# Will this change to a Trainium2 kernel pass its check?

The kernel runs 3 model parts in a row (tinystar, lstm, stablelm) on the 8 cores of one Trainium2 chip. It is written with Tile and Bass and kept as a source tree under src/, which a build step joins into one file. The check builds it, runs it in the instruction-level simulator with the race detector on, and compares the outputs with a reference. The source before the change passes.

## The change

~~~diff
--- a/src/common/norm.py
+++ b/src/common/norm.py
@@ -1,6 +1,7 @@
+from src.common import transpose
+from src.common.arena import Span
 from src.common.kit import ACT, ALU, BF16, F32
-from src.common.arena import Span
-P, STATS, AGGR = 128, 6, 2
+P, STATS = 128, 6
 def spans(prefix, width, first, last):
     return [
         Span(f"{prefix}_stats", [P, 8, STATS], F32, first, last),
@@ -18,12 +19,15 @@
     nc.gpsimd.tensor_tensor(out=mom[:, 2:3], in0=mom[:, 1:2], in1=k.consts.minus_half[:], op=ALU.pow)
     nc.vector.tensor_scalar(out=unit[:], in0=x, scalar1=mom[:, 0:1], scalar2=mom[:, 2:3], op0=ALU.subtract, op1=ALU.mult)
     return unit
-def gain_bias(k, out, ps, gain, bias, n, source=lambda i: i):
-    nc = k.nc
-    for i in range(n):
-        s = source(i)
+def turned(k, prefix, unit, out, gain, bias, blocks, spread=False):
+    nc, halves = k.nc, [k.arena.bank(f"{prefix}_norm", [P, blocks // 2, P], BF16, nth=n) for n in range(2)]
+    for i in range(blocks):
+        transpose.block(k, halves[i % 2][:, i // 2, :], unit, i, blocks if spread else 1)
+    for i in range(out.shape[1]):
+        src, g, b = halves[i % 2][:, i % blocks // 2, :], gain[:, i : i + 1], bias[:, i : i + 1]
         if i % 2:
-            nc.scalar.activation(out=out[:, i, :], in_=ps[:, s * P : (s + 1) * P], func=ACT.Identity, scale=gain[:, i : i + 1], bias=bias[:, i : i + 1])
-            continue
-        k.mark = nc.vector.tensor_scalar(out=out[:, i, :], in0=ps[:, s * P : (s + 1) * P], scalar1=gain[:, i : i + 1], scalar2=bias[:, i : i + 1], op0=ALU.mult, op1=ALU.add)
+            nc.scalar.activation(out=out[:, i, :], in_=src, func=ACT.Identity, scale=g, bias=b)
+        else:
+            nc.vector.tensor_scalar(out=out[:, i, :], in0=src, scalar1=g, scalar2=b, op0=ALU.mult, op1=ALU.add)
+    return out
 
--- a/src/common/transpose.py
+++ b/src/common/transpose.py
@@ -1,8 +1,8 @@
 P = 128
+def block(k, out, src, i, step=1):
+    view = src[:].rearrange("p (f n) -> p n f", n=step)[:, i, :] if step > 1 else src[:, i * P : (i + 1) * P]
+    k.nc.tensor.transpose(out, view, k.consts.ident[:])
 def blocks(k, out, src, n):
     for i in range(n):
-        k.nc.tensor.transpose(out[:, i * P : (i + 1) * P], src[:, i * P : (i + 1) * P], k.consts.ident[:])
-def spread_blocks(k, out, src, n):
-    for i in range(n):
-        k.nc.tensor.transpose(out[:, i * P : (i + 1) * P], src[:].rearrange("p (f n) -> p n f", n=n)[:, i, :], k.consts.ident[:])
+        block(k, out[:, i * P : (i + 1) * P], src, i)
 
--- a/src/schedule.py
+++ b/src/schedule.py
@@ -29,10 +29,14 @@
     with k.exchange.session({f"kv{i}": k.arena.tile(f"t_kv_all{i}")[:] for i in range(LAYERS)}):
         for layer in range(LAYERS):
             hT = t_qkv.normed(k, layer, 0, x_in if layer == 0 else None)
-            every = t_qkv.keys_values(k, layer, hT)
+            if layer == 0:
+                t_load.blanks(k)
+            with by_hand(k, "PE"):
+                every = t_qkv.keys_values(k, layer, hT)
+                qz, out = t_qkv.queries(k, layer, hT)
+                warm.products(k, WARM_EXCHANGE, 1)
             if layer == 0:
                 t_load.mask(k)
-                t_load.blanks(k)
             k.stream.hold(every)
             for part in ("o", "up", "down")[layer == 0 :]:
                 t_load.weights(k, layer, part)
@@ -43,8 +47,6 @@
                 l_load.input_weight(k)
             else:
                 l_load.weights(k)
-            qz, out = t_qkv.queries(k, layer, hT)
-            warm.products(k, WARM_EXCHANGE, 1, out)
             keys, values = t_qkv.spread(k, every)
             mixT = attend.attend(k, qz, keys, values)
             out = t_project.attention_out(k, layer, mixT)
--- a/src/stablelm/plan.py
+++ b/src/stablelm/plan.py
@@ -3,7 +3,7 @@
 from src.common.kit import BF16, CORES, F32
 from src.stablelm.config import CHUNK, CHUNKS, HALF, HEAD, HI, K, LO, LOADS, OWN, OWN_WIDTH, P, PAST, ROT, SCORES, SEQS, TURNS
 PARAM_ROWS = 2 * K
-BANKS = {"s_params": (6,), "s_norm": (6,), "s_qkv": (4,), "s_qT": (6,), "s_scores": (7,), "s_soft": (4,), "s_pT": (7,), "s_new": (6,), "s_values": (4,), "s_out": (4,)}
+BANKS = {"s_params": (6,), "s_norm": (6, 7), "s_qkv": (4,), "s_qT": (6,), "s_scores": (7,), "s_soft": (4,), "s_pT": (7,), "s_new": (6,), "s_values": (4,), "s_out": (4,)}
 def spans():
     out = norm.spans("s", HALF, "l2", "l2") + params.spans("s", PARAM_ROWS, "hand", "hand", "l2")
     out += [
--- a/src/stablelm/qkv.py
+++ b/src/stablelm/qkv.py
@@ -1,15 +1,10 @@
-from src.common import norm, transpose
-from src.common.kit import BF16
+from src.common import norm
 from src.stablelm.config import EPS, HALF, K, KHALF, OWN_WIDTH, P
 CUTS = ((0, 512), (512, 3 * OWN_WIDTH))
 def normed(k):
-    a = k.arena
+    a, p = k.arena, k.params["s"]
     unit = norm.centre(k, "s", a.tile("s_x")[:].rearrange("p c f -> p (c f)"), HALF, EPS, 512)
-    ps = a.bank("s_norm", [P, HALF], BF16)
-    transpose.blocks(k, ps, unit, KHALF)
-    hT, p = a.tile("s_hT"), k.params["s"]
-    norm.gain_bias(k, hT, ps, p.col("g_a"), p.col("b_a"), K, lambda i: i % KHALF)
-    return hT
+    return norm.turned(k, "s", unit, a.tile("s_hT"), p.col("g_a"), p.col("b_a"), KHALF)
 def start(k):
     ps, bias = k.arena.bank("s_qkv", [P, 3 * OWN_WIDTH]), k.arena.tile("s_b_qkv")
     for lo, hi in CUTS:
--- a/src/tinystar/load.py
+++ b/src/tinystar/load.py
@@ -15,7 +15,8 @@
     x_in = a.tile("t_x_in")
     view = k.ins["tinystar_x"].rearrange("(i c j) d -> i c j d", i=BLOCKS, c=CORES)
     for i in range(BLOCKS):
-        nc.scalar.dma_start(out=x_in[RUN * i : RUN * (i + 1), :], in_=view[i, bass.ds(k.pid_act, 1), :, :].rearrange("c j d -> (c j) d"))
+        queue, pid = (nc.sync, k.pid) if i % 2 else (nc.scalar, k.pid_act)
+        queue.dma_start(out=x_in[RUN * i : RUN * (i + 1), :], in_=view[i, bass.ds(pid, 1), :, :].rearrange("c j d -> (c j) d"))
     nc.gpsimd.tensor_copy(a.tile("t_x")[:], x_in[:])
     return x_in
 def vectors(k):
--- a/src/tinystar/plan.py
+++ b/src/tinystar/plan.py
@@ -7,8 +7,8 @@
 FIRST, LAST, END = "t0.norm", "t1.down", "hand"
 PARAM_ROWS = LAYERS * KW + LAYERS * KH + LAYERS
 BANKS = {
-    "t_params": (7,), "t_norm": (7, 5), "t_q": (0,), "t_kv": (2,), "t_vT": (3,), "t_scores": tuple(range(6)), "t_small": (6, 7),
-    "t_out": (0,), "t_up": (0, 1, 2, 3), "t_rows": (6,), "t_y0": (5,), "warm": (4, 6, 7),
+    "t_params": (7,), "t_norm": (5, 4), "t_q": (0,), "t_kv": (2,), "t_vT": (3,), "t_scores": tuple(range(6)), "t_small": (6, 7),
+    "t_out": (0,), "t_up": (0, 1, 2, 3), "t_rows": (6,), "t_y0": (5,), "warm": (3, 6, 7),
 }
 def spans():
     a, z = "setup", LAST
--- a/src/tinystar/qkv.py
+++ b/src/tinystar/qkv.py
@@ -1,14 +1,10 @@
-from src.common import norm, transpose
+from src.common import norm
 from src.common.kit import ALU, BF16, F32
 from src.tinystar.config import BLOCKS, CHUNKS, EPS, HEAD, KW, NORM_CHUNK, P, RUN, WIDTH
 def normed(k, layer, which, x=None):
-    a = k.arena
+    a, cols = k.arena, k.arena.tile("t_norms")
     unit = norm.centre(k, "t", (x or a.tile("t_x"))[:], WIDTH, EPS, NORM_CHUNK)
-    ps = a.bank("t_norm", [P, WIDTH], BF16, nth=which)
-    transpose.spread_blocks(k, ps, unit, KW)
-    hT, cols = a.fresh("t_hT"), a.tile("t_norms")
-    norm.gain_bias(k, hT, ps, cols[:, 2 * which, layer], cols[:, 2 * which + 1, layer], KW)
-    return hT
+    return norm.turned(k, "t", unit, a.fresh("t_hT"), cols[:, 2 * which, layer], cols[:, 2 * which + 1, layer], KW, spread=True)
 def keys_values(k, layer, hT):
     nc, a = k.nc, k.arena
     w = k.stream.take(f"kv{layer}")
~~~

## Review

The diff moves queries and warm.products inside a by_hand(k, "PE") block in src/schedule.py and moves t_load.blanks ahead of keys_values. That hunk comes first: where is by_hand imported from, what is WARM_EXCHANGE, and which calls stand before and after the block?

~~~text
$ cat -n src/schedule.py | sed -n '1,80p'
1	from src.common import consts, stream, warm
2	from src.common.arena import Arena
3	from src.common.exchange import Exchange
4	from src.common.order import by_hand
5	from src.common.stream import Stream
6	from src.lstm import load as l_load, plan as l_plan, project as l_project, start as l_start, step as l_step
7	from src.lstm.config import PAIR, PARTS, STEPS
8	from src.stablelm import inputs as s_inputs, load as s_load, plan as s_plan, project as s_project, qkv as s_qkv, rope, score, soft, value
9	from src.stablelm.config import CHUNKS, HELD, K as K_BLOCKS, LOADS, SCORES, TURNS, VALUES
10	from src.tinystar import attend, ffn, finish, load as t_load, plan as t_plan, project as t_project, qkv as t_qkv
11	from src.tinystar.config import LAYERS, P, RUN
12	STAGES = ["setup"] + [f"t{i}.{s}" for i in range(LAYERS) for s in ("norm", "qkv", "attend", "proj", "up", "down")]
13	STAGES += ["hand"] + [f"l{s}" for s in range(STEPS)] + ["end"]
14	def all_spans():
15	    return consts.spans("setup", "end") + warm.spans("setup", "l2") + stream.spans("setup", RING_LAST) + t_plan.spans() + l_plan.spans() + s_plan.spans()
16	RING_LAST = {i: "t1.proj" for i in range(2, 6)} | {i: "t1.up" for i in range(6, 12)} | {i: "t1.down" for i in (0, 1, 12, 13, 14, 15)}
17	WARM_NORM, WARM_EXCHANGE = 12, 12
18	def flat(tile, lead):
19	    names = " ".join("abc"[: len(tile.shape) - lead])
20	    return tile[:].rearrange(f"p r {names} -> p r ({names})") if len(tile.shape) > 3 else tile[:]
21	def tinystar(k, ahead):
22	    x_in = t_load.tokens(k)
23	    t_load.norms(k)
24	    t_load.weights(k, 0, "kv")
25	    k.stream.hold(x_in[P - RUN :])
26	    t_load.weights(k, 0, "q")
27	    t_load.weights(k, 0, "o")
28	    t_load.vectors(k)
29	    with k.exchange.session({f"kv{i}": k.arena.tile(f"t_kv_all{i}")[:] for i in range(LAYERS)}):
30	        for layer in range(LAYERS):
31	            hT = t_qkv.normed(k, layer, 0, x_in if layer == 0 else None)
32	            every = t_qkv.keys_values(k, layer, hT)
33	            if layer == 0:
34	                t_load.mask(k)
35	                t_load.blanks(k)
36	            k.stream.hold(every)
37	            for part in ("o", "up", "down")[layer == 0 :]:
38	                t_load.weights(k, layer, part)
39	            if layer == 0:
40	                for part in ("kv", "q"):
41	                    t_load.weights(k, 1, part)
42	                s_load.weights(k)
43	                l_load.input_weight(k)
44	            else:
45	                l_load.weights(k)
46	            qz, out = t_qkv.queries(k, layer, hT)
47	            warm.products(k, WARM_EXCHANGE, 1, out)
48	            keys, values = t_qkv.spread(k, every)
49	            mixT = attend.attend(k, qz, keys, values)
50	            out = t_project.attention_out(k, layer, mixT)
51	            warm.products(k, WARM_NORM, 0, out)
52	            hT = t_qkv.normed(k, layer, 1)
53	            ffn.mlp(k, layer, hT, WARM_NORM if layer + 1 < LAYERS else 0)
54	            if layer == 1:
55	                ahead.loads("down", None)
56	    return finish.rounded(k)
57	def lstm(k, y0, y0T, between):
58	    slots = {n: flat(k.arena.tile(f"l_xT{n[1]}"), 2) for n in ("x1", "x2")}
59	    slots |= {f"state{s}": k.arena.tile(f"l_state{s}")[:] for s in range(1, STEPS + 1)}
60	    slots |= {"x3": k.arena.tile("s_x")[:], "mixT": flat(k.arena.tile("s_mixT_all"), 2)}
61	    slots |= {"y0": finish.buffer(k), "y2": s_project.buffer(k)} | {f"y1{n}": l_project.buffer(k, n) for n in range(len(PARTS))}
62	    with k.exchange.session(slots), by_hand(k, "PE", "DVE", "ACT", "POOL"):
63	        l_start.inputs(k, y0T)
64	        warm.products(k, WARM_EXCHANGE, 2)
65	        twice = l_start.state(k)
66	        l_start.own_block(k)
67	        between.turns("hand")
68	        states, banks = [k.arena.tile("l_state0")[:]], l_step.input_parts(k, 0)
69	        for s in range(STEPS):
70	            if s == 2:
71	                l_project.step_rows(k, 1, states[2])
72	                s_inputs.gather(k)
73	            l_step.state_part(k, s, banks, states[s])
74	            mine, twice = l_step.cell(k, s, banks, twice)
75	            states.append(l_step.spread(k, s, mine))
76	            between.sends(s, y0)
77	            between.loads(s, slots["x3"] if s == HELD else None)
78	            if s not in (0, 2):
79	                l_project.step_rows(k, s - 1, states[s])
80	            between.first(s)
~~~

Those lines show by_hand coming from src/common/order, blanks and mask formerly following keys_values, and queries following the weight loads; by_hand itself was not shown. A search for names: which files define by_hand, products, session, bank, fresh and hold?

~~~text
$ grep -rnE 'def (by_hand|products|session|bank|fresh|hold|blanks|mask|queries|keys_values|turned|gain_bias|spread_blocks|tokens|take|tile|share)\b|\.mark\b|gain_bias|spread_blocks|by_hand|_norm"|pid' src
src/tinystar/grid.py:7:def tokens(i):
src/tinystar/plan.py:10:    "t_params": (7,), "t_norm": (7, 5), "t_q": (0,), "t_kv": (2,), "t_vT": (3,), "t_scores": tuple(range(6)), "t_small": (6, 7),
src/tinystar/attend.py:2:from src.common.order import by_hand
src/tinystar/attend.py:25:    with by_hand(k, "PE", "DVE", "ACT", "POOL"):
src/tinystar/load.py:13:def tokens(k):
src/tinystar/load.py:18:        nc.scalar.dma_start(out=x_in[RUN * i : RUN * (i + 1), :], in_=view[i, bass.ds(k.pid_act, 1), :, :].rearrange("c j d -> (c j) d"))
src/tinystar/load.py:30:def mask(k):
src/tinystar/load.py:33:    nc.sync.dma_start(out=a.tile("t_core")[:], in_=table[bass.ds(k.pid, 1), :].rearrange("o p -> p o"))
src/tinystar/load.py:37:def blanks(k):
src/tinystar/qkv.py:7:    ps = a.bank("t_norm", [P, WIDTH], BF16, nth=which)
src/tinystar/qkv.py:8:    transpose.spread_blocks(k, ps, unit, KW)
src/tinystar/qkv.py:10:    norm.gain_bias(k, hT, ps, cols[:, 2 * which, layer], cols[:, 2 * which + 1, layer], KW)
src/tinystar/qkv.py:12:def keys_values(k, layer, hT):
src/tinystar/qkv.py:22:def queries(k, layer, hT):
src/schedule.py:4:from src.common.order import by_hand
src/schedule.py:62:    with k.exchange.session(slots), by_hand(k, "PE", "DVE", "ACT", "POOL"):
src/common/transpose.py:5:def spread_blocks(k, out, src, n):
src/common/norm.py:21:def gain_bias(k, out, ps, gain, bias, n, source=lambda i: i):
src/common/norm.py:28:        k.mark = nc.vector.tensor_scalar(out=out[:, i, :], in0=ps[:, s * P : (s + 1) * P], scalar1=gain[:, i : i + 1], scalar2=bias[:, i : i + 1], op0=ALU.mult, op1=ALU.add)
src/common/warm.py:8:def products(k, count, place, behind=None):
src/common/kit.py:17:        self.pid, self.pid_act = tc.nc.sync.partition_id(), tc.nc.scalar.partition_id()
src/common/arena.py:50:    def tile(self, name):
src/common/arena.py:55:    def fresh(self, name, shape=None, dtype=None):
src/common/arena.py:62:    def bank(self, name, shape, dtype=mybir.dt.float32, nth=0):
src/common/stream.py:15:    def hold(self, arrived):
src/common/stream.py:34:    def take(self, name):
src/common/order.py:3:def by_hand(k, *names):
src/common/exchange.py:12:    def session(self, slots):
src/common/exchange.py:30:                self.cc.remote_dma(place(rank), mine, remote_sem=sem, pid=first.pnc, routing_id=first.rid, dma_engine_mask=mask)
src/lstm/load.py:6:    tile, mine = k.arena.tile(f"l_{name}"), bass.ds(k.pid, 1)
src/lstm/load.py:11:    a, s, mine = k.arena, k.stream, bass.ds(k.pid, 1)
src/stablelm/score.py:30:    def products(chunk):
src/stablelm/inputs.py:7:    src = every.rearrange("p (c b) f -> p c (b f)", b=blocks)[:, bass.ds(k.pid % (CORES // blocks), 1), :]
src/stablelm/plan.py:6:BANKS = {"s_params": (6,), "s_norm": (6,), "s_qkv": (4,), "s_qT": (6,), "s_scores": (7,), "s_soft": (4,), "s_pT": (7,), "s_new": (6,), "s_values": (4,), "s_out": (4,)}
src/stablelm/value.py:27:    def products(chunk):
src/stablelm/qkv.py:8:    ps = a.bank("s_norm", [P, HALF], BF16)
src/stablelm/qkv.py:11:    norm.gain_bias(k, hT, ps, p.col("g_a"), p.col("b_a"), K, lambda i: i % KHALF)
src/stablelm/qkv.py:18:def products(k, ps, hT, blocks):
~~~

The search placed by_hand at src/common/order.py:3, bank at src/common/arena.py:62, products at src/common/warm.py:8, and k.mark in src/common/norm.py:28 only. The diff rewrites normed in src/tinystar/qkv.py and pulls queries forward. What do keys_values, queries and spread in that file read and write, and on which engines?

~~~text
$ cat -n src/tinystar/qkv.py | sed -n '1,60p'
1	from src.common import norm, transpose
2	from src.common.kit import ALU, BF16, F32
3	from src.tinystar.config import BLOCKS, CHUNKS, EPS, HEAD, KW, NORM_CHUNK, P, RUN, WIDTH
4	def normed(k, layer, which, x=None):
5	    a = k.arena
6	    unit = norm.centre(k, "t", (x or a.tile("t_x"))[:], WIDTH, EPS, NORM_CHUNK)
7	    ps = a.bank("t_norm", [P, WIDTH], BF16, nth=which)
8	    transpose.spread_blocks(k, ps, unit, KW)
9	    hT, cols = a.fresh("t_hT"), a.tile("t_norms")
10	    norm.gain_bias(k, hT, ps, cols[:, 2 * which, layer], cols[:, 2 * which + 1, layer], KW)
11	    return hT
12	def keys_values(k, layer, hT):
13	    nc, a = k.nc, k.arena
14	    w = k.stream.take(f"kv{layer}")
15	    ps = a.bank("t_kv", [P, P])
16	    for i in range(KW):
17	        for n in range(2):
18	            nc.tensor.matmul(ps[n * HEAD : (n + 1) * HEAD, :], lhsT=w[:, n, i, :], rhs=hT[:, i, :], start=i == 0, stop=i == KW - 1)
19	    mine = a.fresh("t_kv")
20	    nc.vector.tensor_scalar(out=mine[:], in0=ps[:], scalar1=k.params["t"].col("b_kv", layer, 1), scalar2=None, op0=ALU.add)
21	    return k.exchange.gather(f"kv{layer}", mine[:])
22	def queries(k, layer, hT):
23	    nc, a = k.nc, k.arena
24	    w = [k.stream.take(f"q{layer}{half}") for half in range(2)]
25	    ps = a.bank("t_q", [P, KW, P])
26	    for n in range(KW):
27	        for i in range(KW):
28	            out = nc.tensor.matmul(ps[:, n, :], lhsT=w[i // 3][:, i % 3, n * P : (n + 1) * P], rhs=hT[:, i, :], start=i == 0, stop=i == KW - 1)
29	    qz, bias = a.tile("t_qz"), k.params["t"].col("b_q", layer * KW, KW)
30	    for h in range(2):
31	        rows = slice(h * HEAD, (h + 1) * HEAD)
32	        for lo, hi in ((0, 4), (4, KW)):
33	            spread = bias[rows, lo:hi].unsqueeze(2).to_broadcast([HEAD, hi - lo, P])
34	            nc.vector.tensor_tensor(out=qz[rows, lo:hi, h, :], in0=ps[rows, lo:hi, :], in1=spread, op=ALU.add)
35	    return qz, out
36	def spread(k, every):
37	    nc, a = k.nc, k.arena
38	    keys, vT, values = a.fresh("t_keys"), a.fresh("t_vT"), a.tile("t_values")
39	    order = lambda t: t.rearrange("p i c (r j) -> p i (c r) j", j=RUN)
40	    src = every.rearrange("p r (i j) -> p i r j", j=RUN)
41	    nc.vector.tensor_copy(order(keys[0:HEAD]), src[0:HEAD])
42	    nc.scalar.copy(out=order(keys[HEAD:P]), in_=src[0:HEAD])
43	    nc.gpsimd.tensor_copy(order(vT[HEAD:P]), src[HEAD:P])
44	    ps = a.bank("t_vT", [P, BLOCKS, CHUNKS, HEAD], BF16)
45	    for i in range(BLOCKS):
46	        for c in range(CHUNKS):
47	            nc.tensor.transpose(ps[:, i, c, :], vT[HEAD:P, i, c, :], k.consts.ident[HEAD:P, HEAD:P])
48	    nc.vector.tensor_copy(values[:, :, :, 0:HEAD], ps[:])
49	    return keys, values
~~~

The search placed by_hand at src/common/order.py:3, and the diff wraps keys_values, queries and warm.products in it for PE alone. What does by_hand do for the engines it names?

~~~text
$ cat -n src/common/order.py | sed -n '1,40p'
1	from concourse import mybir
2	ENGINES = {"PE": mybir.EngineType.PE, "DVE": mybir.EngineType.DVE, "ACT": mybir.EngineType.Activation, "POOL": mybir.EngineType.Pool, "SP": mybir.EngineType.SP}
3	def by_hand(k, *names):
4	    return k.tc.manual_schedule(engines={ENGINES[n] for n in names})
5	def behind(k, later, earlier, why):
6	    info = mybir.DependencyInfo(mybir.DependencyClass.NoSync, mybir.DependencyReason.DATA)
7	    one = lambda x: x if hasattr(x, "name") else x.ins
8	    k.tc.add_manual_dep(one(later), one(earlier).name, info, reason=why)
~~~

Line 34 of src/tinystar/qkv.py writes t_qz with DVE from the t_q bank, line 28 fills that bank with PE matmuls, and by_hand opens Tile's manual_schedule for the named engines. The diff splits the t_x_in transfers and moves blanks. In src/tinystar/load.py, what does blanks write, and on which engine?

~~~text
$ cat -n src/tinystar/load.py | sed -n '1,50p'
1	import numpy as np
2	import concourse.bass as bass
3	from src.common.kit import ALU, BF16, CORES, F32
4	from src.common.params import Params
5	from src.tinystar import peak
6	from src.tinystar.config import BLOCKS, CHUNKS, DOWN_ROWS, HEAD, HIDDEN, KH, KW, LAYERS, MASKED, P, RUN, UP_COLS, WIDTH
7	NORMS = ("g_a", "b_a", "g_m", "b_m")
8	def norms(k):
9	    raw, cols = k.arena.tile("t_norms_in"), k.arena.tile("t_norms")
10	    for i, name in enumerate(NORMS):
11	        k.nc.sync.dma_start(out=raw[:, i], in_=k.ins[f"tinystar_{name}"].rearrange("l (p k) -> p l k", p=P))
12	    k.nc.scalar.copy(out=cols[:], in_=raw[:])
13	def tokens(k):
14	    a, nc = k.arena, k.nc
15	    x_in = a.tile("t_x_in")
16	    view = k.ins["tinystar_x"].rearrange("(i c j) d -> i c j d", i=BLOCKS, c=CORES)
17	    for i in range(BLOCKS):
18	        nc.scalar.dma_start(out=x_in[RUN * i : RUN * (i + 1), :], in_=view[i, bass.ds(k.pid_act, 1), :, :].rearrange("c j d -> (c j) d"))
19	    nc.gpsimd.tensor_copy(a.tile("t_x")[:], x_in[:])
20	    return x_in
21	def vectors(k):
22	    rows = lambda name: k.ins[f"tinystar_{name}"].rearrange("l (n p) -> (l n) p", p=P)
23	    entries = [("b_q", LAYERS * KW, [(rows("b_q"), 0, 0)]), ("b_up", LAYERS * KH, [(rows("b_up"), 0, 0)])]
24	    entries += [("b_kv", LAYERS, [(k.ins["tinystar_b_k"], 0, 0), (k.ins["tinystar_b_v"], 0, HEAD)])]
25	    k.params["t"] = Params(k, "t", entries)
26	    bias = k.arena.tile("t_bias")
27	    for i, name in enumerate(("b_o", "b_down")):
28	        src = k.ins[f"tinystar_{name}"].rearrange("l d -> (l d)").unsqueeze(0)
29	        k.nc.sync.dma_start(out=bias[:, i * LAYERS * WIDTH : (i + 1) * LAYERS * WIDTH], in_=src)
30	def mask(k):
31	    a, nc = k.arena, k.nc
32	    table = nc.inline_tensor(np.repeat(RUN * np.arange(CORES), P).reshape(CORES, P).astype(np.float32), name="core_table")
33	    nc.sync.dma_start(out=a.tile("t_core")[:], in_=table[bass.ds(k.pid, 1), :].rearrange("o p -> p o"))
34	    order = a.tile("t_order")
35	    nc.gpsimd.iota(order[:], pattern=[[P, CHUNKS], [-1, RUN]], base=0, channel_multiplier=1, allow_small_or_imprecise_dtypes=True)
36	    nc.gpsimd.tensor_scalar(out=a.tile("t_mask")[:], in0=order[:], scalar1=a.tile("t_core")[:], scalar2=MASKED, op0=ALU.is_gt, op1=ALU.mult)
37	def blanks(k):
38	    k.nc.gpsimd.memset(k.arena.tile("t_qz")[:], 0.0)
39	    k.nc.gpsimd.memset(k.arena.tile("t_values")[:], 1.0)
40	    peak.constants(k)
41	def weights(k, layer, part):
42	    w = lambda name: k.ins[f"tinystar_w_{name}"][layer]
43	    by_k = lambda ap: ap.rearrange("(k p) n -> p k n", p=P)
44	    by_p = lambda ap: ap.rearrange("(p k) n -> p k n", p=P)
45	    s = k.stream
46	    if part == "kv":
47	        s.ring(f"kv{layer}", [P, 2, KW, HEAD], (0, by_p(w("k"))), (1, by_p(w("v"))))
48	    if part in ("q", "o"):
49	        view = (by_p if part == "q" else by_k)(w(part))
50	        for half in range(2):
~~~

blanks writes t_qz and t_values on Pool (lines 38-39 of src/tinystar/load.py), so it must precede queries; the moved call keeps that program order. Line 25 of src/schedule.py holds the stream on the last rows of t_x_in, whose transfers the diff splits over two queues. On which engine does src/common/stream.py order loads, holds and takes, and can earlier takes block?

~~~text
$ cat -n src/common/stream.py | sed -n '1,60p'
1	from src.common.arena import Span
2	from src.common.kit import BF16
3	from src.common.order import behind
4	SLOTS, SLOT_ELEMS = 16, 3072
5	DEPTH = 4
6	def spans(first, last):
7	    return [Span(f"ring{i}", [128, SLOT_ELEMS], BF16, first, last[i]) for i in range(SLOTS)]
8	def corner(ap):
9	    return ap[(slice(0, 1),) * len(ap.shape)]
10	class Stream:
11	    def __init__(self, k):
12	        self.k, self.live, self.gate, self.last = k, {}, None, None
13	        self.slots = self.loads = 0
14	        self.sems = [k.tc.alloc_semaphore(f"stream{i}") for i in range(DEPTH)]
15	    def hold(self, arrived):
16	        self.gate = arrived
17	    def load(self, tile, *parts):
18	        k, sem = self.k, self.sems[self.loads % DEPTH]
19	        if self.gate is not None:
20	            k.nc.gpsimd.tensor_copy(out=corner(tile[:]), in_=corner(self.gate))
21	            self.gate = None
22	        with k.tc.tile_critical(name=f"load{self.loads}", done={(sem, 16 * len(parts)): [tile[:]]}) as section:
23	            for out, src in parts:
24	                k.nc.sync.dma_start(out=out, in_=src).then_inc(sem, 16)
25	        if self.last is not None:
26	            behind(k, section, self.last, "stream order")
27	        self.last = section
28	        self.loads += 1
29	    def ring(self, name, shape, *parts):
30	        tile = self.k.arena.fresh(f"ring{self.slots % SLOTS}", shape, BF16)
31	        self.slots += 1
32	        self.load(tile, *[(tile[:] if cut is None else tile[:, cut], src) for cut, src in parts])
33	        self.live[name] = tile
34	    def take(self, name):
35	        return self.live.pop(name)
~~~

Lines 15-32 of src/common/stream.py copy the gated corner on Pool and then issue on the sync queue; line 35 makes take a lookup without a wait. The diff moves t_norm to banks 5 and 4 and warm place 0 to bank 3. How does the bank method in src/common/arena.py place a name, and does it order successive tenants of a bank?

~~~text
$ cat -n src/common/arena.py | sed -n '1,80p'
1	import random
2	import concourse.bass as bass
3	from concourse import mybir
4	SBUF_LIMIT = 192 * 1024
5	BANK_BYTES = 2048
6	ALIGN = 64
7	WIDTH = {mybir.dt.float32: 4, mybir.dt.int32: 4, mybir.dt.uint32: 4, mybir.dt.bfloat16: 2}
8	def per_partition(shape, dtype):
9	    n = WIDTH[dtype]
10	    for d in shape[1:]:
11	        n *= d
12	    return n
13	class Span:
14	    def __init__(self, name, shape, dtype, first, last, at=None):
15	        self.name, self.shape, self.dtype = name, list(shape), dtype
16	        self.first, self.last, self.at = first, last, at
17	        self.bytes = -(-per_partition(shape, dtype) // ALIGN) * ALIGN
18	def lay(order, live):
19	    done, found = [], {}
20	    for s in order:
21	        a, b = live[s.name]
22	        at = s.at or 0
23	        for lo, hi in sorted((found[o.name], found[o.name] + o.bytes) for o in done if live[o.name][0] <= b and a <= live[o.name][1]):
24	            if at + s.bytes <= lo:
25	                break
26	            assert s.at is None or hi <= at, f"{s.name} is pinned on used bytes"
27	            at = max(at, hi)
28	        found[s.name] = at
29	        done.append(s)
30	    return found, max(found[s.name] + s.bytes for s in order)
31	def place(spans, stages):
32	    index = {s: i for i, s in enumerate(stages)}
33	    live = {s.name: (index[s.first], index[s.last]) for s in spans}
34	    shake, best = random.Random(1), None
35	    for n in range(400):
36	        weight = {s.name: s.bytes * shake.uniform(1 - n / 400, 1) for s in spans}
37	        found, top = lay(sorted(spans, key=lambda s: (s.at is None, -weight[s.name], live[s.name][0])), live)
38	        best = min(best or (top, found), (top, found), key=lambda x: x[0])
39	        if best[0] <= SBUF_LIMIT:
40	            return best[1]
41	    raise AssertionError(f"the plan takes {best[0]} bytes of a partition, {SBUF_LIMIT} are there")
42	class Arena:
43	    def __init__(self, tc, ctx, spans, stages, banks):
44	        assert len({s.name for s in spans}) == len(spans), "two spans share a name"
45	        self.spans = {s.name: s for s in spans}
46	        self.offsets = place(spans, stages)
47	        self.sbuf = ctx.enter_context(tc.tile_pool(name="arena", bufs=1))
48	        self.psum = ctx.enter_context(tc.tile_pool(name="banks", bufs=1, space=bass.MemoryType.PSUM))
49	        self.made, self.count, self.banks = {}, 0, banks
50	    def tile(self, name):
51	        if name not in self.made:
52	            s = self.spans[name]
53	            self.made[name] = self.sbuf.tile(s.shape, s.dtype, name=name, tag=name, offset=self.offsets[name])
54	        return self.made[name]
55	    def fresh(self, name, shape=None, dtype=None):
56	        s = self.spans[name]
57	        self.count += 1
58	        shape, dtype = shape or s.shape, dtype or s.dtype
59	        assert per_partition(shape, dtype) <= s.bytes, f"{name}: {shape} does not fit"
60	        label = f"{name}_{self.count}"
61	        return self.sbuf.tile(list(shape), dtype, name=label, tag=label, offset=self.offsets[name])
62	    def bank(self, name, shape, dtype=mybir.dt.float32, nth=0):
63	        places = self.banks[name]
64	        number, n = places[nth % len(places)], per_partition(shape, dtype)
65	        assert number * BANK_BYTES + n <= 8 * BANK_BYTES
66	        self.count += 1
67	        label = f"{name}_{self.count}"
68	        return self.psum.tile(list(shape), dtype, name=label, tag=label, offset=number * BANK_BYTES)
~~~

Lines 62-68 of src/common/arena.py put a bank tile at number times 2048 and keep no order themselves; line 23 packs SBUF spans by stage. Open hazards: s_norm in bank 7, t_norm in bank 4, warm in bank 3, and t_qz or t_values bytes once blanks precede mask. Which banks and spans do the plans give, and where are banks taken?

~~~text
$ grep -rnE '\.bank\(|BANKS = |"l_[a-zA-Z0-9_]+": \(|"t_up"|warm\.products|s_qkv\.(normed|start)|t_(qz|values|order|core|mask|hT|x_in|kv)"' src
src/tinystar/mix.py:9:    bank = a.bank("t_small", [P, 512], nth=pair)
src/tinystar/project.py:20:    ps = k.arena.bank("t_out", [P, WIDTH])
src/tinystar/plan.py:9:BANKS = {
src/tinystar/plan.py:10:    "t_params": (7,), "t_norm": (7, 5), "t_q": (0,), "t_kv": (2,), "t_vT": (3,), "t_scores": tuple(range(6)), "t_small": (6, 7),
src/tinystar/plan.py:11:    "t_out": (0,), "t_up": (0, 1, 2, 3), "t_rows": (6,), "t_y0": (5,), "warm": (4, 6, 7),
src/tinystar/plan.py:17:        Span("t_x_in", [P, WIDTH], BF16, a, "t0.norm"),
src/tinystar/plan.py:19:        Span("t_core", [P, 1], F32, a, a),
src/tinystar/plan.py:20:        Span("t_order", [P, CHUNKS, RUN], F32, a, a),
src/tinystar/plan.py:21:        Span("t_mask", [P, CHUNKS, RUN], BF16, a, z),
src/tinystar/plan.py:25:        Span("t_hT", [P, KW, P], BF16, FIRST, z),
src/tinystar/plan.py:26:        Span("t_qz", [P, KW, 2, P], BF16, a, z),
src/tinystar/plan.py:27:        Span("t_kv", [P, P], BF16, FIRST, z),
src/tinystar/plan.py:30:        Span("t_values", [P, BLOCKS, CHUNKS, SUMMED], BF16, a, z),
src/tinystar/finish.py:8:    ps = a.bank("t_y0", [P, WIDTH], BF16)
src/tinystar/ffn.py:4:BANKS = 4
src/tinystar/ffn.py:14:    hidT, rows = a.fresh("t_hidT"), a.bank("t_rows", [P, WIDTH])
src/tinystar/ffn.py:16:    ps = [a.bank("t_up", [P, PER, P], nth=b) for b in range(BANKS)]
src/tinystar/attend.py:8:        ps = k.arena.bank("t_scores", [128, cols], nth=3 * pair + b)
src/tinystar/attend.py:13:        mask = k.arena.tile("t_mask")[:].unsqueeze(2).to_broadcast([128, CHUNKS, 2, RUN])
src/tinystar/load.py:15:    x_in = a.tile("t_x_in")
src/tinystar/load.py:33:    nc.sync.dma_start(out=a.tile("t_core")[:], in_=table[bass.ds(k.pid, 1), :].rearrange("o p -> p o"))
src/tinystar/load.py:34:    order = a.tile("t_order")
src/tinystar/load.py:36:    nc.gpsimd.tensor_scalar(out=a.tile("t_mask")[:], in0=order[:], scalar1=a.tile("t_core")[:], scalar2=MASKED, op0=ALU.is_gt, op1=ALU.mult)
src/tinystar/load.py:38:    k.nc.gpsimd.memset(k.arena.tile("t_qz")[:], 0.0)
src/tinystar/load.py:39:    k.nc.gpsimd.memset(k.arena.tile("t_values")[:], 1.0)
src/tinystar/qkv.py:7:    ps = a.bank("t_norm", [P, WIDTH], BF16, nth=which)
src/tinystar/qkv.py:9:    hT, cols = a.fresh("t_hT"), a.tile("t_norms")
src/tinystar/qkv.py:15:    ps = a.bank("t_kv", [P, P])
src/tinystar/qkv.py:19:    mine = a.fresh("t_kv")
src/tinystar/qkv.py:25:    ps = a.bank("t_q", [P, KW, P])
src/tinystar/qkv.py:29:    qz, bias = a.tile("t_qz"), k.params["t"].col("b_q", layer * KW, KW)
src/tinystar/qkv.py:38:    keys, vT, values = a.fresh("t_keys"), a.fresh("t_vT"), a.tile("t_values")
src/tinystar/qkv.py:44:    ps = a.bank("t_vT", [P, BLOCKS, CHUNKS, HEAD], BF16)
src/schedule.py:47:            warm.products(k, WARM_EXCHANGE, 1, out)
src/schedule.py:51:            warm.products(k, WARM_NORM, 0, out)
src/schedule.py:64:        warm.products(k, WARM_EXCHANGE, 2)
src/schedule.py:85:                warm.products(k, WARM_EXCHANGE, 2)
src/schedule.py:116:            warm.products(k, WARM_EXCHANGE, 2)
src/schedule.py:117:            hT, self.ps = s_qkv.normed(k), s_qkv.start(k)
src/common/params.py:21:        ps = a.bank(f"{group}_params", [P, total], BF16)
(56 lines in all)
~~~

t_qz, t_values live from setup to t1.down and t_core, t_order only in setup (src/tinystar/plan.py:19-30), so placement keeps them apart; the cut list did not show the lstm and stablelm banks. t_up holds banks 0-3, which now include warm place 0. In src/tinystar/ffn.py, where do warm products fall against t_up reads?

~~~text
$ cat -n src/tinystar/ffn.py | sed -n '1,50p'
1	from src.common.kit import ACT
2	from src.tinystar.config import DOWN_ROWS, KH, KW, P, UP_COLS, WIDTH
3	from src.tinystar.project import add_rows, bias_row, residual, start_rows
4	BANKS = 4
5	PER = UP_COLS // P
6	UPS, DOWNS = KH // PER, KH // DOWN_ROWS
7	def up_products(nc, ps, w, hT):
8	    for n in range(PER):
9	        for i in range(KW):
10	            last = nc.tensor.matmul(ps[:, n, :], lhsT=w[:, i, n * P : (n + 1) * P], rhs=hT[:, i, :], start=i == 0, stop=i == KW - 1)
11	    return last
12	def mlp(k, layer, hT, warm):
13	    nc, a = k.nc, k.arena
14	    hidT, rows = a.fresh("t_hidT"), a.bank("t_rows", [P, WIDTH])
15	    up, down = ([k.stream.take(f"{n}{layer}{c}") for c in range(count)] for n, count in (("up", UPS), ("down", DOWNS)))
16	    ps = [a.bank("t_up", [P, PER, P], nth=b) for b in range(BANKS)]
17	    bias = k.params["t"].col("b_up", layer * KH, KH)
18	    made, left = k.sem("mlp_made"), k.sem("mlp_left")
19	    done = {(made, c + 1): [up[c][:]] for c in range(UPS)} | {(made, UPS + c + 1): [down[c][:]] for c in range(DOWNS)}
20	    done[made, UPS] += [hT[:]]
21	    done[made, UPS + DOWNS] += [rows[:], hidT[:], a.tile("t_bias")[:], k.consts.ones[:]]
22	    done[left, UPS] = [hidT[:], k.params["t"].cols[:]] + [p[:] for p in ps]
23	    zeros = k.arena.tile("zeros")
24	    if warm:
25	        done[made, UPS + DOWNS + 1] = [zeros[:], ps[-1][:]]
26	    with k.tc.tile_critical(name=f"mlp{layer}", done=done):
27	        start_rows(k, rows, bias_row(k, 1, layer))
28	        for c in range(UPS):
29	            if c >= BANKS:
30	                nc.tensor.wait_ge(left, c - BANKS + 1)
31	            up_products(nc, ps[c % BANKS], up[c], hT).then_inc(made, 1)
32	            nc.scalar.wait_ge(made, c + 1)
33	            for n in range(PER):
34	                f = c * PER + n
35	                gelu = nc.scalar.activation(out=hidT[:, f, :], in_=ps[c % BANKS][:, n, :], func=ACT.Gelu_apprx_tanh, bias=bias[:, f : f + 1])
36	            gelu.then_inc(left, 1)
37	        for c in range(DOWNS):
38	            nc.tensor.wait_ge(left, c * DOWN_ROWS // PER + 1)
39	            for n in range(DOWN_ROWS):
40	                f = c * DOWN_ROWS + n
41	                out = add_rows(k, rows, hidT[:, f, :], down[c][:, n, :], f == KH - 1)
42	            out.then_inc(made, 1)
43	        for n in range(warm):
44	            out = nc.tensor.matmul(ps[-1][:], lhsT=zeros[:, 0:P], rhs=zeros[:], start=True, stop=True)
45	        if warm:
46	            out.then_inc(made, 1)
47	    residual(k, rows)
~~~

In lines 16-47 of src/tinystar/ffn.py the fillers write the t_up bank, and the warm tile of src/schedule.py:51 comes before mlp takes bank 3. Still open is s_norm in bank 7. In the rest of src/schedule.py, what runs around the s_qkv.normed call at line 117, and which held banks cross it?

~~~text
$ cat -n src/schedule.py | sed -n '80,159p'
80	            between.first(s)
81	            if s % PAIR == 1 and s + 1 < STEPS:
82	                banks = l_step.input_parts(k, s + 1)
83	            between.then(s)
84	            if s < 2:
85	                warm.products(k, WARM_EXCHANGE, 2)
86	        l_project.step_rows(k, STEPS - 1, states[STEPS])
87	        between.last()
88	class Between:
89	    def __init__(self, k):
90	        self.k, self.raw = k, {}
91	    def load(self, chunk):
92	        if chunk < CHUNKS:
93	            self.raw[chunk] = s_load.keys(self.k, chunk)
94	        else:
95	            s_load.values(self.k, chunk - CHUNKS)
96	    def turn(self, chunk):
97	        s_load.turn(self.k, chunk, self.raw.pop(chunk))
98	    def loads(self, s, arrived):
99	        if arrived is not None:
100	            self.k.stream.hold(arrived)
101	        for chunk in LOADS.get(s, ()):
102	            self.load(chunk)
103	    def turns(self, s):
104	        for chunk in TURNS.get(s, ()):
105	            self.turn(chunk)
106	    def sends(self, s, y0):
107	        if s == 3:
108	            finish.send(self.k, y0)
109	        if s == PARTS[0][1] + 1:
110	            l_project.send(self.k, 0)
111	        if s == PARTS[1][1] + 1:
112	            l_project.send(self.k, 1)
113	    def first(self, s):
114	        k = self.k
115	        if s == 2:
116	            warm.products(k, WARM_EXCHANGE, 2)
117	            hT, self.ps = s_qkv.normed(k), s_qkv.start(k)
118	            s_qkv.products(k, self.ps, hT, range(K_BLOCKS))
119	        if s == 5:
120	            self.values(s)
121	            self.mixT = value.mix(k, self.ps, self.new_ps)
122	    def then(self, s):
123	        k = self.k
124	        if s == 2:
125	            self.turns("qkv")
126	            self.qkv = s_qkv.rows(k, self.ps)
127	            rope.turn(k, self.qkv)
128	        if s == 3:
129	            self.qd, self.ps = score.columns(k, self.qkv), score.start(k)
130	            score.new_key(k, self.qkv)
131	        self.turns(s)
132	        if s in SCORES:
133	            score.past(k, self.ps, self.qd, range(*SCORES[s]))
134	        if s == 4:
135	            p = soft.softmax(k, score.stored(k, self.ps))
136	            self.new_ps = value.new_part(k, self.qkv)
137	            self.pd, self.ps = value.columns(k, p), value.start(k)
138	            self.values(s)
139	        if s == 5:
140	            s_load.out_weight(k)
141	            finish.store(k)
142	        if s == 6:
143	            l_project.store(k, 0)
144	        if s == 7:
145	            s_project.output(k, self.mixT)
146	    def values(self, s):
147	        value.past(self.k, self.ps, self.pd, range(*VALUES[s]))
148	    def last(self):
149	        k = self.k
150	        l_project.send(k, 2)
151	        s_project.store(k)
152	        l_project.store(k, 1)
153	        l_project.store(k, 2)
154	def run(tc, ctx, kit):
155	    k = kit
156	    k.arena = Arena(tc, ctx, all_spans(), STAGES, t_plan.BANKS | l_plan.BANKS | s_plan.BANKS)
157	    k.stream, k.exchange, k.params = Stream(k), Exchange(k), {}
158	    k.consts = consts.Consts(k)
159	    warm.clear(k)
~~~

Line 116 of src/schedule.py puts a place 2 warm tile directly before s_qkv.normed, in bank 7 if src/common/warm.py uses place as nth. Three points decide s_norm: is KHALF even, does s_hT have K as second dimension, and which lstm, stablelm or warm tiles use bank 7? The search looks for these, with KW, BLOCKS and RUN.

~~~text
$ grep -rnE 'KHALF\b.*=|\bHALF = |\bHALF, .* = |^(P|K|KW|RUN|BLOCKS|CORES|WIDTH)\b.* = |\bKW = |"s_hT"|^BANKS = |bank\("[lsw]|bank\(f"|nth=place|"l_[a-z0-9]+": \(|peak|def constants|t_x"' src
src/tinystar/peak.py:17:def constants(k):
src/tinystar/config.py:1:P = 128
src/tinystar/config.py:3:KW, KH = WIDTH // P, HIDDEN // P
src/tinystar/config.py:4:BLOCKS, RUN = 4, 32
src/tinystar/project.py:15:    x = k.arena.tile("t_x")
src/tinystar/plan.py:4:from src.tinystar import grid, peak
src/tinystar/plan.py:9:BANKS = {
src/tinystar/plan.py:18:        Span("t_x", [P, WIDTH], F32, a, END),
src/tinystar/plan.py:39:    out += peak.spans(FIRST, z)
src/tinystar/finish.py:7:    nc.vector.tensor_copy(y0[:], a.tile("t_x")[:])
src/tinystar/ffn.py:4:BANKS = 4
src/tinystar/attend.py:3:from src.tinystar import grid, mix, peak
src/tinystar/attend.py:29:                tops[it] = peak.over_keys(k, it, banks[it])
src/tinystar/attend.py:31:                peak.subtract(k, banks[it - 1], tops.pop(it - 1))
src/tinystar/load.py:5:from src.tinystar import peak
src/tinystar/load.py:19:    nc.gpsimd.tensor_copy(a.tile("t_x")[:], x_in[:])
src/tinystar/load.py:40:    peak.constants(k)
src/tinystar/qkv.py:6:    unit = norm.centre(k, "t", (x or a.tile("t_x"))[:], WIDTH, EPS, NORM_CHUNK)
src/common/params.py:3:P = 128
src/common/params.py:21:        ps = a.bank(f"{group}_params", [P, total], BF16)
src/common/transpose.py:1:P = 128
src/common/norm.py:3:P, STATS, AGGR = 128, 6, 2
src/common/warm.py:3:P, COLS = 128, 512
src/common/warm.py:9:    zeros, ps = k.arena.tile("zeros"), k.arena.bank("warm", [P, COLS], nth=place)
src/common/kit.py:8:CORES = 8
src/common/arena.py:7:WIDTH = {mybir.dt.float32: 4, mybir.dt.int32: 4, mybir.dt.uint32: 4, mybir.dt.bfloat16: 2}
src/common/consts.py:3:P = 128
src/lstm/step.py:7:        ps = a.bank("l_gates", [P, len(gates), PAIR * SEQS], nth=b)
src/lstm/config.py:1:P = 128
src/lstm/config.py:3:K = WIDTH // P
src/lstm/config.py:10:BANKS = ((G, I), (F,), (O,))
src/lstm/start.py:25:    ps = a.bank("l_start", [P, K + 2, SEQS], BF16)
src/lstm/project.py:5:    ps = a.bank("l_rows", [SEQS, P])
src/lstm/plan.py:7:BANKS = {"l_gates": (0, 1, 2), "l_rows": (3,), "l_start": (7,)}
src/stablelm/soft.py:6:    ps, new, e, p = a.bank("s_soft", [P, OWN, PAST]), a.tile("s_new"), a.tile("s_e"), a.tile("s_p")
src/stablelm/config.py:1:P = 128
src/stablelm/config.py:3:HALF = WIDTH // 2
src/stablelm/config.py:4:K, KHALF = WIDTH // P, HALF // P
src/stablelm/score.py:20:    ps = a.bank("s_qT", [P, 2, SEQS], BF16)
src/stablelm/score.py:27:    return k.arena.bank("s_scores", [P, SEQS, OWN])
(49 lines in all)
~~~

KHALF is WIDTH//2//P with WIDTH unprinted, and s_hT's shape was not shown; l_gates take banks 0-2, l_rows 3, l_start 7. A possible hazard: plan.py:39 passes FIRST to peak.spans, while t_core and t_order live only in setup, and blanks now precede mask. What does peak.constants, defined at src/tinystar/peak.py:17, write, and in which spans?

~~~text
$ cat -n src/tinystar/peak.py | sed -n '1,50p'
1	from src.common.arena import Span
2	from src.common.kit import ALU, AX, BF16
3	from src.tinystar import grid
4	from src.tinystar.config import BLOCKS, CHUNKS, MASKED, P, RUN
5	RUNS = 2 * BLOCKS
6	SLOTS = BLOCKS * CHUNKS
7	def spans(first, last):
8	    out = [Span("t_minus", [P, P], BF16, "setup", last)]
9	    for i in range(2):
10	        out += [
11	            Span(f"t_slots{i}", [P, SLOTS, RUNS], BF16, "setup", last),
12	            Span(f"t_top{i}", [P, RUNS], BF16, first, last),
13	            Span(f"t_fold{i}", [P, RUNS], BF16, first, last),
14	            Span(f"t_spread{i}", [P, RUNS, RUN], BF16, "setup", last),
15	        ]
16	    return out
17	def constants(k):
18	    k.nc.vector.memset(k.arena.tile("t_minus")[:], -1.0)
19	    for i in range(2):
20	        k.nc.gpsimd.memset(k.arena.tile(f"t_slots{i}")[:], MASKED)
21	        k.nc.gpsimd.memset(k.arena.tile(f"t_spread{i}")[:], 0.0)
22	def over_keys(k, pair, banks):
23	    nc, a, n = k.nc, k.arena, pair % 2
24	    slots, spread, (top, fold) = a.tile(f"t_slots{n}"), a.tile(f"t_spread{n}"), (a.fresh(f"t_{x}{n}") for x in ("top", "fold"))
25	    for b, ps in enumerate(banks):
26	        for i in grid.BLOCKS_OF[b]:
27	            out = slots[:, CHUNKS * i : CHUNKS * (i + 1), :].rearrange("p c (h t) -> p c h t", h=2)[:, :, :, i:]
28	            nc.vector.tensor_reduce(out=out, in_=grid.both(ps, i).rearrange("p c h (t x) -> p c h t x", x=RUN), axis=AX.X, op=ALU.max, apply_transpose=True)
29	    nc.vector.tensor_reduce(out=top[:], in_=slots[:].rearrange("p s r -> p r s"), axis=AX.X, op=ALU.max)
30	    for half in (64, 32):
31	        src = top if half == 64 else fold
32	        nc.vector.tensor_tensor(out=fold[0:half, :], in0=src[0:half, :], in1=src[half : 2 * half, :], op=ALU.max)
33	    ident = k.consts.ident[0:RUN, 0:RUN].unsqueeze(1).to_broadcast([RUN, RUNS, RUN])
34	    nc.vector.tensor_tensor(out=spread[0:RUN], in0=fold[0:RUN, :].unsqueeze(2).to_broadcast([RUN, RUNS, RUN]), in1=ident, op=ALU.mult)
35	    return spread
36	def subtract(k, banks, spread):
37	    cols = spread[:].rearrange("r (h b) x -> r h (b x)", h=2)
38	    for b, ps in enumerate(banks):
39	        for i in grid.BLOCKS_OF[b]:
40	            rhs = cols[:, :, RUN * i :].unsqueeze(1).to_broadcast([P, CHUNKS, 2, grid.tokens(i)])
41	            k.nc.tensor.matmul(grid.both(ps, i), lhsT=k.arena.tile("t_minus")[:], rhs=rhs, start=False, stop=False, skip_group_check=True)
~~~

The constants tiles t_minus, t_slots and t_spread start at setup (src/tinystar/peak.py:8-14), so line 23 of src/common/arena.py keeps them off t_core and t_order; that hazard closes. Open points are WIDTH, the s_hT shape, the body of manual_schedule and the wait on two queues. Does the check agree that the changed kernel passes?

## Verdict

1. The change fixes PE order for kv, queries and warm, moves blanks ahead of mask, splits norm banks and t_x_in queues.
2. blanks clears t_qz on Pool (load.py:38); queries writes t_qz on DVE (qkv.py:34). blanks still precedes queries in program order, so the clear cannot follow it. Closed provided Tile tracks tile writes.
3. blanks now precedes mask. t_qz, t_values (plan.py:26, 30) and t_minus, t_slots, t_spread (peak.py:8-14) start at setup, as do t_core and t_order; arena.py:23 separates spans with overlapping stages. Closed.
4. take is a lookup (stream.py:34-35). Layer 0 q loads are issued at schedule.py:26, layer 1 ones at line 41, both before their queries, so PE order meets no later load. Closed as to issue order.
5. The warm tile moves to bank 3 at schedule.py:51, before mlp takes t_up there (ffn.py:16); the fillers inside use t_up itself (ffn.py:44). t_norm in 5 and 4 is clear of it. Closed.
6. s_norm in bank 7: l_gates, l_rows and l_start use 0-2, 3 and 7, and the place 2 warm tile takes bank 7 immediately before (schedule.py:116). No held gate bank is met.
7. Open: manual_schedule was not read; WIDTH (an even KHALF) and the s_hT shape were not shown; the wait for both t_x_in queues was not read. The old loop over K and the two queues likely leave these safe. The heaviest risk is the manual PE order, which likely adds no cycle.

Forecast: passes.

## The check

~~~text
tile_stack_tinystar_lstm_stablelm.py: 40 modules, 1296 lines
Relative error of output 0 in the simulator: 4.514e-03
Relative error of output 1 in the simulator: 4.790e-03
Relative error of output 2 in the simulator: 5.901e-03
1 passed
~~~

## What the pass rests on

The run printed one pass with relative errors of 4.514e-03, 4.790e-03 and 5.901e-03, so the check agrees with the forecast. The pass did not settle why the order matters. What does the check report when blanks returns to its old place after mask while queries stays at its new, earlier place?

The safety rests on blanks standing ahead of queries in src/schedule.py. blanks clears the whole t_qz tile on Pool and queries writes the head halves into it on DVE. With blanks after mask, Tile likely orders the clear after the writes of layer 0, so attend reads zero queries, every score before the mask is equal, and the attention of layer 0 becomes a plain average. Nothing is unordered or unwritten, so the kernel should run to its end and fail the comparison.

~~~diff
--- a/src/schedule.py
+++ b/src/schedule.py
@@ -29,14 +29,13 @@
     with k.exchange.session({f"kv{i}": k.arena.tile(f"t_kv_all{i}")[:] for i in range(LAYERS)}):
         for layer in range(LAYERS):
             hT = t_qkv.normed(k, layer, 0, x_in if layer == 0 else None)
-            if layer == 0:
-                t_load.blanks(k)
             with by_hand(k, "PE"):
                 every = t_qkv.keys_values(k, layer, hT)
                 qz, out = t_qkv.queries(k, layer, hT)
                 warm.products(k, WARM_EXCHANGE, 1)
             if layer == 0:
                 t_load.mask(k)
+                t_load.blanks(k)
             k.stream.hold(every)
             for part in ("o", "up", "down")[layer == 0 :]:
                 t_load.weights(k, layer, part)
~~~

Wrong values: the build and the race detector should pass, and the comparison with the reference should fail on output 0, likely on the later outputs as well, because layer 0 would attend with zero queries.

~~~text
tile_stack_tinystar_lstm_stablelm.py: 40 modules, 1295 lines
Relative error of output 0 in the simulator: 3.765e-01
Relative error of output 1 in the simulator: 3.091e-01
Relative error of output 2 in the simulator: 3.863e-01
E   AssertionError: relative error 3.764519e-01 > 2e-2 in output 0
E   assert 0.37645186249121626 < 0.02
1 failed
~~~

## Why

In src/tinystar/load.py, blanks clears the whole of t_qz on Pool; queries in src/tinystar/qkv.py writes the head halves of t_qz on DVE. The change moves queries ahead of mask in src/schedule.py and blanks ahead of keys_values, so the clear still comes before queries in program order. With only blanks put back after mask, behind queries, the build and the run finished, but output 0 had a relative error of 3.765e-01 against a limit of 2e-2; the changed kernel had 4.514e-03. That fits a late clear of t_qz, though no run printed t_qz itself. The runs do not isolate the new banks, the PE order or the two t_x_in queues. In these runs, blanks ahead of queries held, and blanks behind queries failed on values.

Read before the verdict: src/schedule.py:1-80, src/tinystar/qkv.py:1-60, src/common/order.py:1-40, src/tinystar/load.py:1-50, src/common/stream.py:1-60, src/common/arena.py:1-80, src/tinystar/ffn.py:1-50, src/schedule.py:80-159, src/tinystar/peak.py:1-50.
